# Will this change to a Trainium2 kernel pass its check?

The kernel runs 3 model parts in a row (ditxl, bertb, codegen350) on the 8 cores of one Trainium2 chip. It is written with Tile and Bass and kept as a source tree under src/, which a build step joins into one file. The check builds it, runs it in the instruction-level simulator with the race detector on, and compares the outputs with a reference. The source before the change passes.

## The change

~~~diff
--- a/src/stream_order.py
+++ b/src/stream_order.py
@@ -10,17 +10,17 @@
     b.rows(k)
     b.first(k)
     g.rows(k)
-    g.keys(k, 2)
+    g.keys(k, 2), b.up(k, 0)
     wait(s.x_mix0, RECV)
-    b.up(k, 0), b.up(k, 1)
+    b.up(k, 1)
     wait(s.at_pv, 2)
+    b.up(k, 2)
     wait(s.x_h2_02, RECV)
-    b.up(k, 2)
+    b.up(k, 3)
     wait(s.x_hand1, RECV)
     wait(s.op_pe, 10)
-    b.up(k, 3), b.down(k, 0), b.down(k, 1)
+    b.down(k, 0), b.down(k, 1), b.down(k, 2)
     wait(s.x_bmix, RECV)
-    b.down(k, 2)
     wait(s.rd_pe, 3)
     b.down(k, 3), g.keys(k, 3), g.keys(k, 0)
     wait(s.bo_pe, 3)
~~~

## Review

The change moves the b.up and b.down calls in src/stream_order.py relative to waits: b.up 0 leaves the wait on x_mix0, b.up 2 leaves x_h2_02, b.up 3 leaves x_hand1 and op_pe, and b.down 2 leaves x_bmix. Which files does src/ hold, and where are the load modules?

~~~text
$ wc -l src/*
    1 src/NAME
   12 src/bertb/config.py
   63 src/bertb/ff.py
   19 src/bertb/heads.py
   30 src/bertb/load.py
   44 src/bertb/oproj.py
   14 src/bertb/out.py
   34 src/bertb/plan.py
   70 src/bertb/qkv.py
  206 src/build.py
    8 src/codegen350/config.py
   59 src/codegen350/ff.py
   34 src/codegen350/keys.py
   24 src/codegen350/load.py
   38 src/codegen350/plan.py
   59 src/codegen350/qkv.py
   45 src/codegen350/rot.py
   84 src/codegen350/scores.py
   27 src/common/arena.py
  129 src/common/attn.py
   30 src/common/exchange.py
   18 src/common/kernel.py
   46 src/common/norm_t.py
   14 src/common/sems.py
   15 src/common/setup.py
   14 src/common/stream.py
    4 src/common/warm.py
   24 src/ditxl/columns.py
   14 src/ditxl/config.py
   54 src/ditxl/down.py
   31 src/ditxl/heads.py
   44 src/ditxl/ln1.py
   48 src/ditxl/load.py
   97 src/ditxl/mod.py
   60 src/ditxl/oproj.py
   16 src/ditxl/out.py
   16 src/ditxl/own.py
   53 src/ditxl/plan.py
   66 src/ditxl/qkv.py
   21 src/ditxl/stats.py
   32 src/ditxl/up.py
   27 src/main.py
   51 src/plan.py
  179 src/schedule.py
   37 src/stream_order.py
 2011 total
~~~

The listing shows src/bertb/load.py with 30 lines and src/plan.py with 51. What tensors do b.up and b.down write?

~~~text
$ cat -n src/bertb/load.py | sed -n '1,30p'
1	from src.common.stream import issue, issue_by_rank
2	from src.bertb import config as c
3	ROW_DMAS = 11
4	def rows(k):
5	    t, sp = k.t, k.sp
6	    sp.wait_ge(k.s.su_pool, 9)
7	    for at, name, n in (
8	        (c.B_V, "bertb_b_v", 6), (c.B_O, "bertb_b_o", 6), (c.G_A, "bertb_g_a", 6), (c.B_A, "bertb_b_a", 6), (c.B_DOWN, "bertb_b_down", 6),
9	        (c.G_M, "bertb_g_m", 6), (c.B_M, "bertb_b_m", 6), (c.C_GA, "codegen350_g_a", 8), (c.C_BA, "codegen350_b_a", 8),
10	        (c.C_UP, "codegen350_b_up", 4), (c.C_DOWN, "codegen350_b_down", 8),
11	    ):
12	        sp.dma_start(t.b_rows[at : at + n, :], k.ins[name].rearrange("(n p) -> n p", p=128)).then_inc(k.s.rows_b, 16)
13	    sp.dma_start(t.b_up[:], k.ins["bertb_b_up"].rearrange("(n p) -> n p", p=128)).then_inc(k.s.rows_u, 16)
14	def first(k):
15	    t, g = k.t, lambda n: k.ins["bertb_" + n]
16	    def mine(rank):
17	        at = slice(128 * c.pair(rank), 128 * c.pair(rank) + 128)
18	        small = [(t.b_rows[i : i + 2, :64], g("b_" + n)[at].rearrange("(h e) -> h e", e=64)) for i, n in ((c.B_Q, "q"), (c.B_K, "k"))]
19	        return small + [(t.b_wqkv[:, i], g("w_" + n)[:, at].rearrange("(k p) n -> p k n", p=128)) for i, n in enumerate("qkv")]
20	    issue_by_rank(k, c.BROWS, 5, mine)
21	    issue(k, c.WO, [(t.b_wo[:], g("w_o").rearrange("(k p) n -> p k n", p=128))])
22	def cut(k, i):
23	    g = lambda n: k.ins["bertb_" + n].rearrange("(k p) n -> p k n", p=128)
24	    t = k.t
25	    up, dn = (t.b_wup0, t.b_wup1, t.b_wup2, t.b_wup3)[i], (t.b_wdn0, t.b_wdn1, t.b_wdn2, t.b_wdn3)[i]
26	    return (up[:], g("w_up")[:, :, 768 * i : 768 * i + 768]), (dn[:], g("w_down")[:, 6 * i : 6 * i + 6, :])
27	def up(k, i):
28	    issue(k, c.WUP[i], [cut(k, i)[0]])
29	def down(k, i):
30	    issue(k, c.WDN[i], [cut(k, i)[1]])
~~~

The listing shows src/bertb/plan.py with 34 lines. Which offsets does it give to the tensors of the bertb layer?

~~~text
$ cat -n src/bertb/plan.py | sed -n '1,34p'
1	from concourse import mybir
2	from src.common.arena import run
3	from src.bertb.config import D, E, FF, HC, KC, L, NT, ROWS, T
4	BF, F32 = mybir.dt.bfloat16, mybir.dt.float32
5	def columns(at):
6	    return run(at, ("b_rows", [ROWS, 128], BF, "load", "qkv"), ("b_cols", [128, ROWS], F32, "qkv", "cout"), ("b_up", [HC, 128], BF, "load", "bup"))
7	UP, DN = [128, KC, 768], [128, 6, D]
8	def first(at):
9	    return run(
10	        at,
11	        ("b_wqkv", [128, 3, KC, 128], BF, "load", "bqkv"), ("b_wo", [128, KC, D], BF, "load", "boproj"), ("b_pT", [128, 2, NT, T], BF, "battn", "battn"),
12	        ("b_wup0", UP, BF, "load", "bup"), ("b_wup1", UP, BF, "load", "bup"),
13	    )
14	def ff(at):
15	    return run(at, ("b_wup2", UP, BF, "oproj", "bup"), ("b_wup3", UP, BF, "oproj", "bup"), ("b_wdn0", DN, BF, "oproj", "bdn"))
16	def over_round0(at):
17	    return run(at, ("b_wdn3", DN, BF, "bqkv", "bdn"))
18	def over_wo(at):
19	    return run(at, ("b_wdn1", DN, BF, "upc", "bdn"), ("b_wdn2", DN, BF, "upc", "bdn"), ("b_out", [L, D], BF, "bout", "bout"))
20	def over_up(at):
21	    return run(at, ("b_hid", [128, HC, L], BF, "bup", "bdn"), ("b_x1b", [128, KC, L], F32, "bup", "bdn"))
22	def acts(at):
23	    ch = [128, KC, L]
24	    return run(
25	        at,
26	        ("b_xa", [128, 8, KC, L], BF, "upc", "bqkv"),
27	        *((f"b_{n}{h}", [128, T], BF, "upc", "battn") for n in ("qT", "kT") for h in range(2)),
28	        ("b_vT", [128, T], BF, "bqkv", "bqkv"), ("b_vA", [128, NT, 2, E + 1], BF, "upc", "battn"),
29	        ("b_nmax", [128, 2 * NT], BF, "battn", "battn"), ("b_rec", [128, NT, 1], F32, "battn", "battn"),
30	        ("b_mix", [128, NT, 128], BF, "battn", "battn"), ("b_mr", [L, 8, 128], BF, "upc", "boproj"), ("b_mT", ch, BF, "boproj", "boproj"),
31	        ("b_xb", ch, F32, "bqkv", "boproj"), ("b_r", ch, F32, "boproj", "bdn"), ("b_rb", ch, BF, "boproj", "bdn"), ("b_c", ch, BF, "boproj", "bdn"),
32	        ("b_sq", ch, BF, "boproj", "bdn"), ("b_rstd", [128, L], F32, "boproj", "bdn"), ("b_t", ch, BF, "boproj", "bdn"),
33	        ("b_x1", ch, BF, "boproj", "bdn"), ("b_y", ch, BF, "bdn", "bout"),
34	    )
~~~

b.up i loads b_wup0..3 and b.down i loads b_wdn0..3, one call each; bertb/plan.py gives sizes and phases but the base offsets come from elsewhere. What does src/plan.py set as bases?

~~~text
$ cat -n src/plan.py | sed -n '1,51p'
1	from concourse import mybir
2	from src.common.arena import BASE, END, run
3	from src.bertb import plan as b
4	from src.codegen350 import plan as c
5	from src.ditxl import plan as d
6	BF, F32 = mybir.dt.bfloat16, mybir.dt.float32
7	f, z = "load", "cout"
8	CONST, at = run(
9	    0,
10	    ("ident", [128, 128], BF, f, z), ("ones", [128, 128], BF, f, z), ("ident_f", [128, 128], F32, f, z), ("eps6", [128, 1], F32, f, z), ("eps5", [128, 1], F32, f, z),
11	)
12	D_COLS, at = d.columns(at)
13	B_COLS, at = b.columns(at)
14	C_CONSTS, EARLY_AT = c.consts(at)
15	EARLY, MIDDLE_AT = d.early(EARLY_AT)
16	D_FF, b_ff_at = d.ff(EARLY_AT)
17	B_FF, k0_at = b.ff(b_ff_at)
18	K0, k0_end = c.key(k0_at, 0, "oproj")
19	B_ROUND0, round0_end = b.over_round0(EARLY_AT)
20	C_RECEIVED, received_end = c.received(round0_end)
21	C_WO, _ = c.wo(EARLY_AT)
22	C_WEIGHTS, weights_end = c.weights(b_ff_at)
23	MIDDLE, ROWS_AT = d.middle(MIDDLE_AT)
24	ff_at = MIDDLE_AT + 20736
25	B_OVER_WO, over_wo_end = b.over_wo(MIDDLE_AT)
26	V012, _ = c.values(MIDDLE_AT, 0, 1, 2)
27	V3, _ = c.values(b_ff_at + 18432, 3)
28	C_VALUES = C_RECEIVED + V012 + V3 + C_WO
29	B_OVER_UP, k1_at = b.over_up(ff_at)
30	K1, k1_end = c.key(k1_at, 1, "bup")
31	ROWS, FIRST_AT = d.rows(ROWS_AT)
32	B_ACTS, acts_end = b.acts(ROWS_AT)
33	B_FIRST, k2_at = b.first(FIRST_AT)
34	C_WQKV, _ = c.wqkv(FIRST_AT)
35	C_ACTS, c_acts_end = c.acts(FIRST_AT + 13824)
36	K2, k3_at = c.key(k2_at, 2, "load")
37	K3, end = c.key(k3_at, 3, "load")
38	PLAN = CONST + D_COLS + B_COLS + C_CONSTS + EARLY + D_FF + B_FF + C_VALUES + C_WEIGHTS + MIDDLE + B_ROUND0 + B_OVER_WO + B_OVER_UP
39	PLAN += C_WQKV + ROWS + B_ACTS + B_FIRST + C_ACTS + K0 + K1 + K2 + K3
40	FREE = END - BASE - end
41	assert received_end <= EARLY_AT + 2 * 6912 and k0_end <= MIDDLE_AT and weights_end <= k0_at and over_wo_end <= ff_at and k1_end <= ff_at + 10368
42	assert c_acts_end <= k2_at and acts_end <= FIRST_AT, (c_acts_end - k2_at, acts_end - FIRST_AT)
43	assert FREE >= 0, FREE
44	LOADED = {"late_f": {"c_wdn"}, "late_v": {"c_v0", "c_v1", "c_v2", "c_v3", "c_wo"}}
45	LATE = LOADED["late_f"] | LOADED["late_v"]
46	NEW = {"c_nmax", "c_mrow", "c_ps", "c_dd", "c_u", "c_mix", "c_part"}
47	SUM = {"c_part", "c_pr", "c_blk", "c_y", "ident"}
48	NOT_FIRST = {"c_sb", "c_hid"}
49	FIRST = {n for n, *_ in PLAN} - LATE - NEW - NOT_FIRST - SUM | {"ident"}
50	SCORES = NOT_FIRST | {"c_k0", "c_k1", "c_k2", "c_k3", "c_qbd", "c_hT", "c_wup", "c_nm", "b_cols", "ident", "d_pr1", "d_mod", "d_r", "d_y", "d_out"}
51	SECOND = NEW | LATE | {"c_sb", "c_nm", "c_p", "c_xm", "c_z", "c_v", "c_hid", "c_hrow", "c_fr", "c_bdn", "ones", "ident"}
~~~

The layout of src/ditxl/plan.py is needed beside that of bertb.

~~~text
$ cat -n src/ditxl/plan.py | sed -n '1,53p'
1	from concourse import mybir
2	from src.common.arena import run
3	from src.ditxl.config import D, E, KC, L, M1, M2, NT, ROWS, T
4	BF, F32 = mybir.dt.bfloat16, mybir.dt.float32
5	def columns(at):
6	    col = [128, KC]
7	    return run(
8	        at,
9	        ("d_rows", [ROWS, 128], BF, "load", "ln1"), ("d_cols", [128, ROWS], F32, "ln1", "cattn"), ("d_bm", [128, M2], F32, "ln1", "attn"),
10	        ("d_rows1", [M1, 128], BF, "load", "ln1"), ("d_b1", [128, M1], F32, "ln1", "ln1"), ("d_cond", [2, 128], BF, "load", "ln1"), ("d_cc", [128, 2], F32, "ln1", "ln1"),
11	        ("d_th", [128, 2], F32, "ln1", "ln1"), ("d_half", [128, 2], F32, "ln1", "ln1"), ("d_silu", [128, 2], BF, "ln1", "attn"),
12	        ("d_m1", [128, M1], F32, "ln1", "ln1"), ("d_m1r", [M1, 128], F32, "ln1", "ln1"),
13	        ("d_sh1", col, F32, "ln1", "qkv"), ("d_sc1", col, F32, "ln1", "qkv"),
14	        ("d_m2", [128, M2], F32, "qkv", "attn"), ("d_m2r", [M2, 128], F32, "qkv", "attn"),
15	        ("d_mod", [128, 4, KC], F32, "attn", "cattn"), ("d_mbo", col, F32, "attn", "oproj"), ("d_mbd", col, F32, "attn", "cattn"),
16	        ("d_st", [128, NT, 3, 6], F32, "ln1", "ln1"), ("d_mv", [128, NT, 2], F32, "ln1", "ln1"), ("d_rs", [128, NT], F32, "ln1", "ln1"),
17	        ("d_nmax", [128, 2 * NT], BF, "attn", "attn"), ("d_rec", [128, NT, 1], F32, "attn", "attn"),
18	    )
19	def early(at):
20	    x, at = run(at, ("d_x", [128, NT, D], BF, "load", "ln1"), ("d_xh", [128, 3, D], BF, "ln1", "ln1"))
21	    p, _ = run(x[0][3], ("d_pT", [128, 2, NT, T], BF, "attn", "attn"))
22	    qk, _ = run(x[0][3], ("d_qk", [128, NT, 288], BF, "qkv", "qkv"))
23	    xt, at = run(at, ("d_xT", [128, KC, T], BF, "ln1", "ln1"), ("d_wm1", [128, 128 * M1], BF, "load", "ln1"), ("d_wm1b", [16, 128 * M1], BF, "load", "ln1"))
24	    w, _ = run(xt[0][3], ("d_wm2", [128, 128 * M2], BF, "qkv", "attn"), ("d_wm2b", [16, 128 * M2], BF, "qkv", "attn"))
25	    rest, at = run(
26	        at,
27	        ("d_hT", [128, KC, T], BF, "ln1", "qkv"), ("d_wqkv", [128, 3, KC, 144], BF, "load", "qkv"),
28	        *((f"d_{n}T{h}", [128, T], BF, "load", "attn") for n in "qk" for h in range(2)), ("d_vA", [128, NT, 2, E + 1], BF, "load", "attn"),
29	    )
30	    return x + p + qk + xt + w + rest, at
31	def middle(at):
32	    return run(at, ("d_wo", [128, KC, D], BF, "load", "oproj"), ("d_wup", [128, KC, 576], BF, "load", "boproj"), ("d_wdn", [128, 5, D], BF, "load", "cqkv"))
33	def rows(at):
34	    ch, f = [128, 2, KC, L], "oproj"
35	    first, mid = run(
36	        at,
37	        ("d_mix", [128, NT, 144], BF, "attn", "attn"), ("d_mr", [L, 2, 8, 144], BF, "load", f), ("d_xo", [2 * L, D], BF, "load", f),
38	        ("d_xb", ch, F32, "attn", f), ("d_mT", ch, BF, f, f), ("d_rb", ch, BF, f, f), ("d_c", ch, BF, f, f),
39	        ("d_sq", ch, BF, f, f), ("d_rstd", [128, 2, L], F32, f, f), ("d_t", ch, BF, f, f),
40	    )
41	    blocks, _ = run(mid, ("d_m1a", [M1, 8, 128], F32, "load", "ln1"), ("d_m2a", [M2, 8, 128], F32, "load", "attn"))
42	    last, end = run(
43	        mid,
44	        ("d_h2", ch, BF, f, "upn"), ("d_out", [L, 2, D], BF, "upn", "cattn"), ("d_r", ch, F32, f, "cattn"), ("d_y", ch, BF, "dnc", "cattn"),
45	    )
46	    return first + blocks + last, end
47	def ff(at):
48	    every = [128, 8, KC, L]
49	    return run(
50	        at,
51	        ("d_h2a0", every, BF, "oproj", "upn"), ("d_pr0", every, BF, "oproj", "upn"), ("d_h2a1", every, BF, "oproj", "boproj"),
52	        ("d_hid", [128, 5, 384], BF, "upc", "cqkv"), ("d_part", every, BF, "dnc", "cattn"), ("d_pr1", every, BF, "oproj", "cattn"),
53	    )
~~~

The calls up and down go through issue of src/common/stream.py. Which waits and semaphores does issue itself carry?

~~~text
$ cat -n src/common/stream.py | sed -n '1,14p'
1	RING = 8
2	NAMES = [f"stream{i}" for i in range(RING)]
3	def issue(k, first, loads):
4	    for i, (dst, src) in enumerate(loads, first):
5	        if i >= RING:
6	            k.sp.wait_ge(k.ring[i % RING], 16 * (i // RING))
7	        k.sp.dma_start(dst, src).then_inc(k.ring[i % RING], 16)
8	def issue_by_rank(k, first, count, loads_of):
9	    for i in range(first, first + count):
10	        if i >= RING:
11	            k.sp.wait_ge(k.ring[i % RING], 16 * (i // RING))
12	    for arm in k.sp.switch_core_id(n=128):
13	        for i, (dst, src) in enumerate(loads_of(arm.logical % 8), first):
14	            k.sp.dma_start(dst, src).then_inc(k.ring[i % RING], 16)
~~~

The lines show that issue itself waits only for load i-8 on the same ring slot, and the issue order stays, so the order after earlier users of the bytes has to come from other waits. Hazards: (a) b_wup0 before x_mix0, (b) b_wup2 and b_wup3 over early ditxl tensors, (c) b_wdn2 over d_wo, d_wup or d_wdn, (d) blocking on SP. What are M1 and M2?

~~~text
$ cat -n src/ditxl/config.py | sed -n '1,14p'
1	D, T, E, FF = 1152, 768, 72, 4608
2	KC = 9
3	NT = 6
4	SCALE = 0.11785113
5	EPS = 1e-6
6	HID = 576
7	CHUNKS = [128, 128, 128, 128, 64]
8	L = 48
9	HALVES = (1, 0)
10	PIECES = 3
11	AUG = 96
12	M1, M2 = 18, 36
13	B_MOD, B_O, B_DOWN, B_V, B_UP, B_Q, B_K, ROWS = 0, 36, 45, 54, 63, 68, 70, 72
14	X, WM1, WK, WO, WM2, XO, WUP, WDN = (0, 1, 4, 5, 6, 7), 2, 8, 9, 11, 13, 15, 16
~~~

With M1 18 and M2 36 and src/ditxl/plan.py, offsets from EARLY_AT are: b_wup2 38400 to 47616, b_wup3 47616 to 56832; d_wm2b 29952 to 39168, d_wm1b 39168 to 43776, d_hT 43776 to 57600. b_wdn2 lies over d_wo. Where does src/ditxl/mod.py read d_wm1b?

~~~text
$ cat -n src/ditxl/mod.py | sed -n '1,80p'
1	from src.common import exchange
2	from src.common.kernel import ACT, ALU, BF
3	from src.common.setup import IDENT
4	from src.common.stream import RING
5	from src.ditxl import config as c
6	def cond(k, bank):
7	    t, s = k.t, k.s
8	    k.pe.wait_ge(s.su_pool, IDENT)
9	    k.pe.wait_ge(s.rows_m, 32)
10	    ps = k.bank(bank, dt=BF)[:, :2]
11	    k.pe.transpose(ps, t.d_cond[:], t.ident[:2, :2]).then_inc(s.md_pe, 1)
12	    k.dve.wait_ge(s.md_pe, 1)
13	    k.dve.tensor_copy(t.d_cc[:], ps).then_inc(s.md_dve, 1)
14	    k.act.wait_ge(s.md_dve, 1)
15	    k.act.activation(t.d_th[:], t.d_cc[:], ACT.Tanh, scale=0.5).then_inc(s.md_act, 1)
16	    k.dve.wait_ge(s.md_dve, 1)
17	    k.dve.tensor_scalar(t.d_half[:], t.d_cc[:], 0.5, None, ALU.mult).then_inc(s.md_dve, 1)
18	def silu(k):
19	    t, s = k.t, k.s
20	    k.dve.wait_ge(s.md_dve, 2)
21	    k.dve.wait_ge(s.md_act, 1)
22	    k.dve.scalar_tensor_tensor(t.d_silu[:], t.d_th[:], 1.0, t.d_half[:], ALU.add, ALU.mult).then_inc(s.md_dve, 1)
23	def sums(k, ps, w, blocks, load):
24	    t, s, pe = k.t, k.s, k.pe
25	    pe.wait_ge(k.ring[load % RING], 16 * (load // RING + 1))
26	    pe.wait_ge(s.md_dve, 3)
27	    for b in blocks:
28	        pe.matmul(ps[:, b : b + 1], w[:, 128 * b : 128 * b + 128], t.d_silu[:, 0:1], start=b == 0, stop=False, skip_group_check=True)
29	def rest(k, ps, w, n, load, mine, pe_at):
30	    t, s, pe, dve = k.t, k.s, k.pe, k.dve
31	    pe.wait_ge(k.ring[load % RING], 16 * (load // RING + 1))
32	    for b in range(n):
33	        last = pe.matmul(ps[:, b : b + 1], w[:, 128 * b : 128 * b + 128], t.d_silu[:16, 1:2], start=False, stop=True, skip_group_check=True)
34	    last.then_inc(s.md_pe, 1)
35	    dve.wait_ge(s.md_pe, pe_at + 1)
36	    dve.tensor_copy(mine[:], ps[:, :n]).then_inc(s.md_dve, 1)
37	def rows(k, ps, n, mine, out, pe_at, dve_at):
38	    t, s, pe, dve = k.t, k.s, k.pe, k.dve
39	    pe.wait_ge(s.md_dve, dve_at + 1)
40	    pe.wait_ge(s.su_pool, IDENT + 1)
41	    pe.matmul(ps[:n, :128], mine[:], t.ident_f[:], start=True, stop=True).then_inc(s.md_pe, 1)
42	    dve.wait_ge(s.md_pe, pe_at + 2)
43	    dve.tensor_copy(out[:], ps[:n, :128]).then_inc(s.md_dve, 1)
44	    k.pool.wait_ge(s.md_dve, dve_at + 2)
45	def total(k, bank, n, every, sem, dve_at):
46	    t, s, pe = k.t, k.s, k.pe
47	    pe.wait_ge(sem, exchange.RECV)
48	    pe.wait_ge(s.md_dve, dve_at + 2)
49	    for r in range(8):
50	        last = pe.matmul(k.bank(bank)[:, :n], every[:, r, :], t.ident_f[:n, :n], start=r == 0, stop=r == 7)
51	    last.then_inc(s.md_pe, 1)
52	def first(k, bank):
53	    t, ps = k.t, k.bank(bank)
54	    sums(k, ps, t.d_wm1, range(c.M1), c.WM1)
55	    rest(k, ps, t.d_wm1b, c.M1, c.WM1 + 1, t.d_m1, 1)
56	    rows(k, ps, c.M1, t.d_m1, t.d_m1r, 1, 3)
57	    exchange.gather(k, t.d_m1a[:], t.d_m1r[:], k.s.x_m1, "R b f -> S b R f")
58	def first_total(k, bank):
59	    total(k, bank, c.M1, k.t.d_m1a, k.s.x_m1, 3)
60	def first_columns(k, bank):
61	    t, s, dve = k.t, k.s, k.dve
62	    ps = k.bank(bank)
63	    dve.wait_ge(s.md_pe, 4)
64	    dve.wait_ge(s.b1_dve, 1)
65	    dve.tensor_add(t.d_sh1[:], ps[:, 0:9], t.d_b1[:, 0:9]).then_inc(s.md_dve, 1)
66	    dve.tensor_add(t.d_sc1[:], ps[:, 9:18], t.d_b1[:, 9:18]).then_inc(s.md_dve, 1)
67	def apply_first(k):
68	    t, s, dve, act = k.t, k.s, k.dve, k.act
69	    dve.wait_ge(s.md_dve, 7)
70	    dve.wait_ge(s.ln_ev, c.NT)
71	    act.wait_ge(s.md_dve, 7)
72	    act.wait_ge(s.ln_ev, c.NT)
73	    for j in range(c.KC):
74	        sc, sh = t.d_sc1[:, j : j + 1], t.d_sh1[:, j : j + 1]
75	        if j % 3 == 2:
76	            act.activation(t.d_hT[:, j, :], t.d_xT[:, j, :], ACT.Identity, bias=sh, scale=sc).then_inc(s.md_ha, 1)
77	        else:
78	            dve.tensor_scalar(t.d_hT[:, j, :], t.d_xT[:, j, :], sc, sh, ALU.mult, ALU.add).then_inc(s.md_h, 1)
79	def second_sums(k, bank):
80	    sums(k, k.bank(bank), k.t.d_wm2, range(c.M2), c.WM2)
~~~

mod.first reads d_wm1b through mod.rest, on PE. The order of at_pv increments decides when the stream may pass the wait of value 2. What does src/ditxl/heads.py interleave with the two heads?

~~~text
$ cat -n src/ditxl/heads.py | sed -n '1,31p'
1	from src.common import attn
2	from src.ditxl import config as c
3	from src.ditxl import columns, mod, qkv
4	def heads(k):
5	    t = k.t
6	    zero = dict(pe=0, max=0, row=0, exp=0, pv=0, mix=0)
7	    return attn.Heads(c.NT, c.E, c.AUG, c.SCALE, (0, 2, 6), (4, 5), (t.d_qT0, t.d_qT1), (t.d_kT0, t.d_kT1), t.d_vA, t.d_pT, t.d_nmax, t.d_rec, t.d_mix, zero)
8	def run(k):
9	    a, s, pe = heads(k), k.s, k.pe
10	    tile = lambda i: (attn.s_tile(k, a, 0, i), attn.maximum(k, a, 0, i))
11	    b0, b1 = a.o_banks
12	    qkv.tokens(k)
13	    columns.columns(k, 4)
14	    qkv.turn(k, 0)
15	    qkv.empty_turn(k, k.act, 0, 0), qkv.empty_turn(k, k.dve, 1, 0)
16	    qkv.turn(k, 1)
17	    qkv.empty_turn(k, k.act, 0, 1), qkv.empty_turn(k, k.act, 1, 1)
18	    pe.wait_ge(s.qt_dve, 1)
19	    tile(0)
20	    pe.wait_ge(s.qt_act, 2)
21	    tile(1)
22	    pe.wait_ge(s.qt_act, 3)
23	    tile(2)
24	    pe.wait_ge(s.co_dve, 1)
25	    qkv.v(k, 0)
26	    tile(3), tile(4), tile(5)
27	    qkv.v(k, 1)
28	    attn.row(k, a, 0, 0)
29	    attn.empty_row(k, a, 0, 0, k.act)
30	    pe.wait_ge(s.qv_act, 2)
31	    attn.second_half(k, a, lambda: mod.second_sums(k, b1), lambda: mod.second_rest(k, b1), lambda: (columns.second_biases(k), mod.second_rows(k, b0)))
~~~

heads.py passes second_sums and second_rest to attn.second_half. Where does second_half of src/common/attn.py run them relative to the increments of at_pv at lines 81 to 129?

~~~text
$ cat -n src/common/attn.py | sed -n '81,129p'
81	def pv(k, a, h, i):
82	    s, pe, n = k.s, k.pe, a.n
83	    pe.wait_ge(s.at_exp, a.b["exp"] + h * n + i + 1)
84	    w = a.e + 1
85	    o = k.bank(a.o_banks[h])
86	    for j in range(n):
87	        last = pe.matmul(o[:, w * j : w * j + w], a.pT[:, h, i, 128 * j : 128 * j + 128], a.vA[:, i, h, :w], start=i == 0 and j == 0, stop=i == n - 1, skip_group_check=True)
88	    if i == n - 1:
89	        last.then_inc(s.at_pv, 1)
90	def finish(k, a, h):
91	    s, dve, n, w = k.s, k.dve, a.n, a.e + 1
92	    o = k.bank(a.o_banks[h])[:, : n * w].rearrange("p (j w) -> p j w", w=w)
93	    dve.wait_ge(s.at_pv, a.b["pv"] + h + 1)
94	    if h == 1:
95	        dve.wait_ge(s.at_mix, a.b["mix"] + 2)
96	    dve.reciprocal(a.rec[:], o[:, :, a.e : a.e + 1]).then_inc(s.at_mix, 1)
97	    dve.wait_ge(s.at_mix, a.b["mix"] + 2 * h + 1)
98	    dve.tensor_mul(a.mix[:, :, a.e * h : a.e * h + a.e], o[:, :, : a.e], a.rec[:].to_broadcast([128, n, a.e])).then_inc(s.at_mix, 1)
99	def second_half(k, a, first=None, second=None, third=None):
100	    n = a.n
101	    row(k, a, 0, 1)
102	    empty_row(k, a, 0, 1, k.act)
103	    for i in range(n):
104	        s_tile(k, a, 1, i)
105	        maximum(k, a, 1, i)
106	        t_tile(k, a, 0, i)
107	        exp(k, a, 0, i)
108	        if i:
109	            pv(k, a, 0, i - 1)
110	    if first:
111	        first()
112	    row(k, a, 1, 0)
113	    empty_row(k, a, 1, 0, k.dve)
114	    pv(k, a, 0, n - 1)
115	    row(k, a, 1, 1)
116	    empty_row(k, a, 1, 1, k.dve)
117	    if second:
118	        second()
119	    for i in range(n):
120	        t_tile(k, a, 1, i)
121	        exp(k, a, 1, i)
122	        if i == 1 and third:
123	            third()
124	        if i:
125	            pv(k, a, 1, i - 1)
126	        else:
127	            finish(k, a, 0)
128	    pv(k, a, 1, n - 1)
129	    finish(k, a, 1)
~~~

b_wup2, b_wup3 and b_wdn2 may share bytes with d_wm1, d_wm1b, d_wm2b, d_hT and d_wo. Which lines of src name these tensors, as writers or readers?

~~~text
$ grep -rnE 'd_wm1|d_wm2|d_hT|d_wo\b|b_wup|b_wdn|d_wup|c_k0|c_v|c_wup' src
src/ditxl/plan.py:23:    xt, at = run(at, ("d_xT", [128, KC, T], BF, "ln1", "ln1"), ("d_wm1", [128, 128 * M1], BF, "load", "ln1"), ("d_wm1b", [16, 128 * M1], BF, "load", "ln1"))
src/ditxl/plan.py:24:    w, _ = run(xt[0][3], ("d_wm2", [128, 128 * M2], BF, "qkv", "attn"), ("d_wm2b", [16, 128 * M2], BF, "qkv", "attn"))
src/ditxl/plan.py:27:        ("d_hT", [128, KC, T], BF, "ln1", "qkv"), ("d_wqkv", [128, 3, KC, 144], BF, "load", "qkv"),
src/ditxl/plan.py:32:    return run(at, ("d_wo", [128, KC, D], BF, "load", "oproj"), ("d_wup", [128, KC, 576], BF, "load", "boproj"), ("d_wdn", [128, 5, D], BF, "load", "cqkv"))
src/ditxl/mod.py:54:    sums(k, ps, t.d_wm1, range(c.M1), c.WM1)
src/ditxl/mod.py:55:    rest(k, ps, t.d_wm1b, c.M1, c.WM1 + 1, t.d_m1, 1)
src/ditxl/mod.py:76:            act.activation(t.d_hT[:, j, :], t.d_xT[:, j, :], ACT.Identity, bias=sh, scale=sc).then_inc(s.md_ha, 1)
src/ditxl/mod.py:78:            dve.tensor_scalar(t.d_hT[:, j, :], t.d_xT[:, j, :], sc, sh, ALU.mult, ALU.add).then_inc(s.md_h, 1)
src/ditxl/mod.py:80:    sums(k, k.bank(bank), k.t.d_wm2, range(c.M2), c.WM2)
src/ditxl/mod.py:82:    rest(k, k.bank(bank), k.t.d_wm2b, c.M2, c.WM2 + 1, k.t.d_m2, 4)
src/ditxl/up.py:13:            last = pe.matmul(k.bank(BANKS[m])[:n, :384], t.d_wup[:, j, 128 * m : 128 * m + n], t.d_h2a0[:, :, j, :], start=j == 0, stop=j == c.KC - 1)
src/ditxl/up.py:30:        last = pe.matmul(k.bank(bank)[:n, :384], t.d_wup[:, j, 128 * m : 128 * m + n], t.d_h2a1[:, :, j, :], start=j == 0, stop=j == c.KC - 1)
src/ditxl/load.py:35:    issue(k, c.X[0], [tile(0), tile(1), (t.d_wm1[:], wm[0:128, :one]), (t.d_wm1b[:], wm[128:144, :one]), tile(2), tile(3), tile(4), tile(5)])
src/ditxl/load.py:43:    issue(k, c.WO, [(t.d_wo[:, :5, :], wo[:, :5, :]), (t.d_wo[:, 5:, :], wo[:, 5:, :])])
src/ditxl/load.py:46:    issue(k, c.WM2, [(t.d_wm2[:], wm[0:128, one:]), (t.d_wm2b[:], wm[128:144, one:])])
src/ditxl/load.py:48:    issue(k, c.WUP, [(t.d_wup[:], kp(g("w_up"))), (t.d_wdn[:, :4, :], kp(wdn[0:512, :])), (t.d_wdn[:64, 4, :], wdn[512:576, :])])
src/ditxl/qkv.py:23:            last = pe.matmul(k.bank(TILE_BANK[n])[:, :288], t.d_hT[:, j, 128 * n : 128 * n + 128], t.d_wqkv[:, 0:2, j, :], start=j == 0, stop=j == c.KC - 1)
src/ditxl/qkv.py:39:            last = pe.matmul(ps[:, 144 * i : 144 * i + 144], t.d_hT[:, j, n : n + 128], t.d_wqkv[:, 2, j, :], start=j == 0, stop=j == c.KC - 1)
src/ditxl/oproj.py:36:                last = pe.matmul(out[:, c.L * m : c.L * m + c.L], t.d_wo[:, j, 128 * f : 128 * f + 128], t.d_mT[:, u, j, :], start=j == 0, stop=j == c.KC - 1)
src/plan.py:44:LOADED = {"late_f": {"c_wdn"}, "late_v": {"c_v0", "c_v1", "c_v2", "c_v3", "c_wo"}}
src/plan.py:50:SCORES = NOT_FIRST | {"c_k0", "c_k1", "c_k2", "c_k3", "c_qbd", "c_hT", "c_wup", "c_nm", "b_cols", "ident", "d_pr1", "d_mod", "d_r", "d_y", "d_out"}
src/plan.py:51:SECOND = NEW | LATE | {"c_sb", "c_nm", "c_p", "c_xm", "c_z", "c_v", "c_hid", "c_hrow", "c_fr", "c_bdn", "ones", "ident"}
src/bertb/ff.py:22:                w = (t.b_wup0, t.b_wup1, t.b_wup2, t.b_wup3)[m // 6]
src/bertb/ff.py:45:                w = (t.b_wdn0, t.b_wdn1, t.b_wdn2, t.b_wdn3)[j // 6]
src/bertb/plan.py:12:        ("b_wup0", UP, BF, "load", "bup"), ("b_wup1", UP, BF, "load", "bup"),
src/bertb/plan.py:15:    return run(at, ("b_wup2", UP, BF, "oproj", "bup"), ("b_wup3", UP, BF, "oproj", "bup"), ("b_wdn0", DN, BF, "oproj", "bdn"))
src/bertb/plan.py:17:    return run(at, ("b_wdn3", DN, BF, "bqkv", "bdn"))
src/bertb/plan.py:19:    return run(at, ("b_wdn1", DN, BF, "upc", "bdn"), ("b_wdn2", DN, BF, "upc", "bdn"), ("b_out", [L, D], BF, "bout", "bout"))
src/bertb/load.py:25:    up, dn = (t.b_wup0, t.b_wup1, t.b_wup2, t.b_wup3)[i], (t.b_wdn0, t.b_wdn1, t.b_wdn2, t.b_wdn3)[i]
src/codegen350/ff.py:12:            last = pe.matmul(ps[:, m, :], t.c_wup[:, j, 128 * m : 128 * m + 128], t.c_hT[:, j, :], start=j == 0, stop=j == c.KC - 1)
src/codegen350/plan.py:19:    return run(at, *((f"c_v{i}", CACHE, BF, "bout", "cattn") for i in pieces))
src/codegen350/plan.py:25:    return run(at, ("c_wup", [128, KC, 512], BF, "bdn", "cattn"), ("c_wdn", [128, 4, D], BF, "bdn", "cout"))
src/codegen350/plan.py:32:        ("c_q", h, BF, "cqkv", "cattn"), ("c_k", h, BF, "cqkv", "cattn"), ("c_v", [64, 2, B], BF, "cqkv", "cattn"), ("c_qbd", [128, 4, B], BF, "cqkv", "cattn"),
src/codegen350/scores.py:65:        v = (t.c_v0, t.c_v1, t.c_v2, t.c_v3)[b // c.PIECE][:, b % c.PIECE, :]
src/codegen350/scores.py:76:    dve.tensor_mul(t.c_u[:], t.c_ps[:64], t.c_v[:]).then_inc(s.cs_dve, 1)
src/codegen350/load.py:11:    issue(k, c.KEYS[i], [piece(k, "k_past", i, (k.t.c_k0, k.t.c_k1, k.t.c_k2, k.t.c_k3)[i])])
src/codegen350/load.py:17:    dst, name = ((k.t.c_wup, "w_up"), (k.t.c_wdn, "w_down"))[i]
src/codegen350/load.py:20:    k.sp.dma_start(*piece(k, "v_past", i, (k.t.c_v0, k.t.c_v1, k.t.c_v2, k.t.c_v3)[i])).then_inc(k.s.late_v, 16)
src/codegen350/qkv.py:39:        act.copy(t.c_v[:, h, :], k.bank(BANKS["v"])[64 * h : 64 * h + 64, : c.B]).then_inc(s.cq_act, 1)
src/codegen350/keys.py:7:    return (t.c_k0, t.c_k1, t.c_k2, t.c_k3)[b // c.PIECE], b % c.PIECE
~~~

PE reads d_wm2b at mod.py:82 and d_hT at ditxl/qkv.py:23 and 39, both ahead of at_pv 2: heads.py calls qkv.tokens and qkv.v (lines 12, 25 and 27) before second_half, and attn.py lines 117 to 128 place second_rest before the last pv. d_wo is read at oproj.py:36. The wait for op_pe 10 counts increments from the projections and norm of src/ditxl/oproj.py. Which PE instructions precede the tenth?

~~~text
$ cat -n src/ditxl/oproj.py | sed -n '1,60p'
1	from src.common import exchange
2	from src.common.kernel import ALU, BF
3	from src.common.norm_t import Norm, affine, center, copies, mean_pe, scaled, variance
4	from src.common.stream import RING
5	from src.ditxl import config as c
6	PE, DVE, ACT = 6, 15, 6
7	TURN = (0, 4)
8	GROUP = ((1, 2, 3), (5, 0, 4))
9	STATS = ((6, 7), (5, 0))
10	def send_mix(k):
11	    t, s = k.t, k.s
12	    k.pool.wait_ge(s.at_mix, 4)
13	    for u, h in enumerate(c.HALVES):
14	        exchange.scatter(k, t.d_mr[:, u], t.d_mix[64 * h : 64 * h + 64], (s.x_mix0, s.x_mix1)[u], "R (S a) j f -> S (a j) R f")
15	def project(k, u):
16	    t, s, pe, dve = k.t, k.s, k.pe, k.dve
17	    mr = t.d_mr[:, u].rearrange("p r f -> p (r f)")
18	    ps = k.bank(TURN[u], dt=BF)[:, : c.KC * c.L].rearrange("p (f l) -> p f l", l=c.L)
19	    pe.wait_ge((s.x_mix0, s.x_mix1)[u], exchange.RECV)
20	    if u == 0:
21	        pe.wait_ge(s.bc_dve, 1)
22	    for f in range(c.KC):
23	        last = pe.transpose(ps[:, f, :], mr[:, 128 * f : 128 * f + 128], t.ident[: c.L, : c.L])
24	    last.then_inc(s.op_pe, 1)
25	    dve.wait_ge(s.op_pe, PE * u + 1)
26	    dve.tensor_tensor(t.d_mT[:, u], ps, t.d_cols[:, c.B_V : c.B_V + 9].unsqueeze(2).to_broadcast([128, c.KC, c.L]), ALU.add).then_inc(s.op_dve, 1)
27	    pe.wait_ge(s.op_dve, DVE * u + 1)
28	    if u == 0:
29	        for i in (c.WO, c.WO + 1):
30	            pe.wait_ge(k.ring[i % RING], 16 * (i // RING + 1))
31	    for g in range(3):
32	        out = k.bank(GROUP[u][g])
33	        for m in range(3):
34	            f = 3 * g + m
35	            for j in range(c.KC):
36	                last = pe.matmul(out[:, c.L * m : c.L * m + c.L], t.d_wo[:, j, 128 * f : 128 * f + 128], t.d_mT[:, u, j, :], start=j == 0, stop=j == c.KC - 1)
37	        last.then_inc(s.op_pe, 1)
38	        dve.wait_ge(s.op_pe, PE * u + 2 + g)
39	        for m in range(3):
40	            f = 3 * g + m
41	            last = dve.scalar_tensor_tensor(t.d_r[:, u, f, :], out[:, c.L * m : c.L * m + c.L], t.d_mod[:, 0, f : f + 1], t.d_xb[:, u, f, :], ALU.mult, ALU.add)
42	        last.then_inc(s.op_dve, 1)
43	def ln2(k, u):
44	    t, s = k.t, k.s
45	    base = {"pe": PE * u + 4, "dve": DVE * u + 1, "act": ACT * u}
46	    return Norm(t.d_r[:, u], t.d_rb[:, u], t.d_c[:, u], t.d_sq[:, u], t.d_rstd[:, u], t.d_t[:, u], t.eps6[:], c.D, STATS[u], (s.op_pe, s.op_dve, s.op_act), base)
47	def ln2_start(k, u):
48	    m = ln2(k, u)
49	    copies(k, m, 3), mean_pe(k, m, 3), center(k, m, 3)
50	def ln2_end(k, u):
51	    m, t = ln2(k, u), k.t
52	    variance(k, m, 3), scaled(k, m, 3), affine(k, m, 3, t.d_h2[:, u], t.d_mod[:, 2, :], t.d_mod[:, 1, :])
53	def send_h2(k, u):
54	    t, s = k.t, k.s
55	    for p in range(c.PIECES):
56	        k.pool.wait_ge(s.op_dve, DVE * u + 6 + 3 * p + 3)
57	        if p and u == 0:
58	            k.pool.wait_ge(s.sent_h2, exchange.SENT * p)
59	        f = slice(3 * p, 3 * p + 3)
60	        exchange.gather(k, (t.d_h2a0, t.d_h2a1)[u][:, :, f, :], t.d_h2[:, u, f, :], getattr(s, f"x_h2_{u}{p}"), "R p k l -> S p R k l", sent=s.sent_h2)
~~~

oproj.py PE 6 plus 4 makes op_pe 10 follow the d_wo reads: it is the last group of project 1. Ring counts could be met by newer loads, but stream.py lines 6 and 7 wait for the previous lap of the slot first, so the ring signals are ordered. Readers of a slot delayed past later laps are left open. Does the changed kernel pass?

## Verdict

1. The change moves SP waits; the loads keep their order, and every wait that a load passes still precedes the fourth down load.
2. b_wup0 loses x_mix0. It lies in b.first at FIRST_AT (plan.py 33), above ROWS; its phase starts at load, and no earlier tenant is placed there.
3. b_wup2, bytes 38400 to 47616 from EARLY_AT, meets d_wm2b (29952 to 39168), d_wm1 (34560 to 39168), d_wm1b (39168 to 43776) and d_hT (from 43776). b_wup3, 47616 to 56832, meets d_hT up to 57600 but not d_wqkv. The reads are PE matmuls: mod.py 54, 55 and 82, ditxl/qkv.py 23 and 39. attn.py runs second_rest at 118, before the last pv of head 1 at 128, so at_pv 2 follows them in PE order. x_h2_02, x_hand1 and op_pe 10 are not needed.
4. b_wdn2, 9216 to 18432 from MIDDLE_AT, lies over d_wo, read at oproj.py 36. Half 0 gives 4 plus 2 op_pe increments, then project 1 gives 4: op_pe 10 is its last group. x_bmix is not needed.
5. Deadlock: no wait is added, and each load moves earlier or stays.
6. Weightiest risk: ring counts. stream.py 6 waits for the previous lap before the next increment, so a count of 16 per lap names one load. A late reader, such as mod.py 25, may see a larger count, likely accepted; no library line read settles this, so it stays open with small weight.

Forecast: passes.

## The check

~~~text
tile_stack_ditxl_bertb_codegen350.py: 43 modules, 1849 lines
Relative error of output 0 in the simulator: 2.491e-03
Relative error of output 1 in the simulator: 5.698e-03
Relative error of output 2 in the simulator: 7.306e-03
1 passed
~~~

## What the pass rests on

The changed kernel passed; the ring counts left open raised no error, and why the check accepts them is not shown. Safety rests on b_wup2 and b_wup3 starting after the attention. send_mix at ditxl/oproj.py:12 waits for at_mix 4, so x_mix0 likely carries the same order as at_pv 2. Does the kernel fail when both waits are gone?

The order of load b_wup2 after the second increment of at_pv guards d_wm2b, read by PE at mod.py:82, and d_hT, read at ditxl/qkv.py:23 and 39. x_mix0 likely implies the same order, since finish waits for at_pv before it raises at_mix to 4 and send_mix waits for that, so both waits before b.up 2 are removed together. The load of b_wup2 then follows neither of them, and SP can write bytes 38400 to 47616 from EARLY_AT while PE still has to read them; the race detector should report a data race.

~~~diff
--- a/src/stream_order.py
+++ b/src/stream_order.py
@@ -11,9 +11,7 @@
     b.first(k)
     g.rows(k)
     g.keys(k, 2), b.up(k, 0)
-    wait(s.x_mix0, RECV)
     b.up(k, 1)
-    wait(s.at_pv, 2)
     b.up(k, 2)
     wait(s.x_h2_02, RECV)
     b.up(k, 3)
~~~

A data race is likely: a RaceCondition between the SP load of b_wup2 on ring slot 3, 27 modulo 8, and a PE read of d_hT or d_wm2b.

~~~text
tile_stack_ditxl_bertb_codegen350.py: 43 modules, 1847 lines
E   concourse.bass_interp.WorkerRaceCondition: Worker process crashed during simulation: 1 (exit code 1), 2 (exit code 1), 3 (exit code 1), 4 (exit code 1), 5 (exit code 1), 6 (exit code 1), 7 (exit code 1), 8 (exit code 1)
E   Worker 1 raised bass_rust.RaceCondition: Single-core race (core 0)
E   WRITE(timed_kernel/b_wup2_159) without proper synchronization with prior op READ(timed_kernel/d_hT_146) which is PE instruction #205, but this WRITE is only synchronized with PE instructions through #111. The current op is SDMA packets on HWDGE queue of SP (qSPDynamicHW) engines 0,1,2,3,4,5,6,7,8,9,10,11,12,13,14,15 (#50 on engine 0).
E   Prior Instruction I-1948 :  PE Matmult wait:S[w_v]>=16 out=[dt.float32@banks_set+2048:[[4096, 128], [1, 144]]] in=[dt.bfloat16@timed_kernel/d_wqkv_147_set+2592:[[3888, 128], [1, 144]], dt.bfloat16@timed_kernel/d_hT_146_set:[[6912, 128], [1, 128]]] start_tensor_calc=True stop_tensor_calc=False tile_size=(128, 128) tile_position=(0, 0)  layer=timed_kernel
E   Current Instruction I-1478 :  SP DMACopy wait:S[stream3]>=48 out=[dt.bfloat16@timed_kernel/b_wup2_159_set:[[4608, 128], [768, 6], [1, 768]]] in=[dt.bfloat16@bertb_w_up_set+1536:[[3072, 128], [393216, 6], [1, 768]]] queue=qSPDynamicHW mode=Copy oob_is_err=True cce_op=AluOpType.bypass single_packet=False ant_dge_precooked=True  update:S[stream3]+=16 layer=timed_kernel
E   Prior READ AP: PhysicalAccessPattern(ap=[[6912, 128], [1, 128]], offset=0, dtype=dt.bfloat16, dynamic_ap_info=None, memref='timed_kernel/d_hT_146', memsetref='timed_kernel/d_hT_146_set', shape_register=None, bass_ap=None)
E   Current WRITE AP: PhysicalAccessPattern(ap=[[4608, 128], [768, 6], [1, 768]], offset=0, dtype=dt.bfloat16, dynamic_ap_info=None, memref='timed_kernel/b_wup2_159', memsetref='timed_kernel/b_wup2_159_set', shape_register=None, bass_ap=None)
E   Shadow view of prior READ:251
E   Shadow view of current WRITE:775
E   Prior Instruction Traceback:
E     File "test_sim_stack_ditxl_bertb_codegen350.py", line 1161, in test_tile_stack_ditxl_bertb_codegen350
E       _rtest()
E     File "test_sim_stack_ditxl_bertb_codegen350.py", line 867, in test_tile_stack_ditxl_bertb_codegen350
E       _ret = tile_stack_ditxl_bertb_codegen350_kernel(tc, ins, outs)
E     File "src/main.py:27, in tile_stack_ditxl_bertb_codegen350_kernel
E       schedule__program(k)
E     File "src/schedule.py:152, in schedule__program
E       schedule__ditxl(k)
E     File "src/schedule.py:33, in schedule__ditxl
E       ditxl_heads__run(k)
E     File "src/ditxl/heads.py:25, in ditxl_heads__run
E       ditxl_qkv__v(k, 0)
E     File "src/ditxl/qkv.py:39, in ditxl_qkv__v
E       last = pe.matmul(ps[:, 144 * i : 144 * i + 144], t.d_hT[:, j, n : n + 128], t.d_wqkv[:, 2, j, :], start=j == 0, stop=j == ditxl_config__KC - 1)
E   Current Instruction Traceback:
E     File "test_sim_stack_ditxl_bertb_codegen350.py", line 1161, in test_tile_stack_ditxl_bertb_codegen350
E       _rtest()
E     File "test_sim_stack_ditxl_bertb_codegen350.py", line 867, in test_tile_stack_ditxl_bertb_codegen350
E       _ret = tile_stack_ditxl_bertb_codegen350_kernel(tc, ins, outs)
E     File "src/main.py:27, in tile_stack_ditxl_bertb_codegen350_kernel
E       schedule__program(k)
E     File "src/schedule.py:150, in schedule__program
E       stream_order__stream(k)
E     File "src/stream_order.py:15, in stream_order__stream
E       bertb_load__up(k, 2)
E     File "src/bertb/load.py:28, in bertb_load__up
E       common_stream__issue(k, bertb_config__WUP[i], [bertb_load__cut(k, i)[0]])
E     File "src/common/stream.py:7, in common_stream__issue
E       k.sp.dma_start(dst, src).then_inc(k.ring[i % common_stream__RING], 16)
E   caused by RuntimeError: in instruction I-1478: OpDebugInfo(OpDebugInfoData { op_name: None, tensorizer_id: None, filename: Some("tile_stack_ditxl_bertb_codegen350.py"), lineno: Some(38), bass_funcname: Some("common_stream__issue"), kernel_name: Some("test_tile_stack_ditxl_bertb_codegen350:timed_kernel"), 
E   (The other workers' errors are in this exception's `raised`, and on stderr.)
1 failed
~~~

## Why

In src/stream_order.py the changed order issues b.up 2 behind the waits for x_mix0 and at_pv 2, but ahead of x_h2_02. By the plan files, b_wup2 shares bytes with d_hT and d_wm2b. PE reads these at ditxl/qkv.py:23 and 39 and mod.py:82, ahead of the matmul that raises at_pv to 2. With both waits removed, the check raised RaceCondition: the write of b_wup2 against the PE read of d_hT at ditxl/qkv.py:39. That run does not separate at_pv 2 from x_mix0, and no run tested the moves of b_wup0, b_wup3 or b_wdn2 alone.

In these runs, the load of b_wup2 held when it stood behind the waits for x_mix0 and at_pv 2, with or without the wait for x_h2_02 ahead of it, and raced when both of those waits were gone.

Read before the verdict: src/bertb/load.py:1-30, src/bertb/plan.py:1-34, src/plan.py:1-51, src/ditxl/plan.py:1-53, src/common/stream.py:1-14, src/ditxl/config.py:1-14, src/ditxl/mod.py:1-80, src/ditxl/heads.py:1-31, src/common/attn.py:81-129, src/ditxl/oproj.py:1-60.
